# Will this change to a Trainium2 kernel pass its check?

The kernel runs 3 model parts in a row (tinystar, lstm, stablelm) on the 8 cores of one Trainium2 chip. It is written with Tile and Bass and kept as a source tree under src/, which a build step joins into one file. The check builds it, runs it in the instruction-level simulator with the race detector on, and compares the outputs with a reference. The source before the change passes.

## The change

~~~diff
--- a/src/common/consts.py
+++ b/src/common/consts.py
@@ -2,7 +2,7 @@
 from src.common.order import Section
 from src.common.types import BF16, F32, P, Act, Alu
 class Consts:
-    def __init__(self, lanes, arena):
+    def __init__(self, lanes, arena, first):
         nc = lanes.nc
         region = arena.region("const")
         self.ident = region.take("ident", [P, P], BF16)
@@ -16,6 +16,7 @@
         self.spark = region.take("spark", [P, 1], F32)
         self.loaded = lanes.dma("consts")
         with Section(lanes, "consts") as s:
+            first(s, self)
             n = s.pool.mark(nc.gpsimd.iota(count[:], [[1, 8]], base=0, channel_multiplier=0, allow_small_or_imprecise_dtypes=True))
             s.sp.wait(s.pool, n)
             s.load(self.loaded, self.core[:], count[:, bass.ds(self.pid, 1)], self.core, count)
--- a/src/duet.py
+++ b/src/duet.py
@@ -2,6 +2,7 @@
 from src.common.order import Section
 from src.common.types import Act
 from src.lstm import cell, project, start, steps
+from src.lstm.config import EARLY
 from src.stablelm import attend, heads, load, output
 class Duet:
     def __init__(self, lanes, arena, c, ls, sl, keys, stream, exchange):
@@ -40,14 +41,14 @@
     def pieces(self):
         low, high = (0, 1), (2, 3)
         return (
-            (self.pump(2), self.second_drive, self.own_inputs(0), self.by_step(2), self.by_step(3), self.drive(1, low), self.turn(4)),
-            (self.pump(2), self.own_inputs(1), self.drive(1, high), self.turn(5)),
-            (self.pump(2), self.project(0), self.first_rows, self.by_step(4), self.by_step(5), self.drive(2, low), self.turn(3)),
-            (self.pump(2), self.own_inputs(2), self.drive(2, high), self.statistics, self.turn(5)),
-            (self.pump(2), self.by_step(6), self.by_step(7), self.drive(3, low), self.turned, self.turn(3)),
-            (self.pump(2), self.own_inputs(3), self.drive(3, high), self.qkv(0), self.turn(5)),
-            (self.pump(2), self.project(1), self.qkv(1), self.turn(4)),
-            (self.pump(2), self.project(2), self.qkv(2), self.rotate),
+            (self.pump(3), self.second_drive, self.own_inputs(0), self.by_step(2), self.by_step(3), self.drive(1, low), self.turn(4)),
+            (self.pump(3), self.own_inputs(1), self.drive(1, high), self.turn(5)),
+            (self.pump(3), self.project(0), self.first_rows, self.by_step(4), self.by_step(5), self.drive(2, low), self.turn(4)),
+            (self.pump(3), self.own_inputs(2), self.drive(2, high), self.statistics, self.turn(5)),
+            (self.pump(3), self.by_step(6), self.by_step(7), self.drive(3, low), self.turned, self.turn(4)),
+            (self.pump(3), self.own_inputs(3), self.drive(3, high), self.qkv(0), self.turn(5)),
+            (self.pump(3), self.project(1), self.qkv(1), self.turn(5)),
+            (self.pump(2), self.project(2), self.qkv(2), self.pump(4), self.rotate),
         )
     def sends(self):
         ls, sl, gather = self.ls, self.sl, self.exchange.gather
@@ -56,13 +57,14 @@
         tokens = lambda: self.outputs.tokens(self.exchange, ls)
         return ((inputs(4),), (inputs(5),), (lambda: gather(sl.x[:], ls.first[:]), inputs(6)), (inputs(7),), (rows(0),), (), (rows(1),),
                 (rows(2), tokens))
-    def run(self, x, outputs):
+    def run(self, outputs):
         self.outputs = outputs
         lanes, arena, c, ls, sl = self.lanes, self.arena, self.c, self.ls, self.sl
-        start.turned(lanes, arena, c, ls, x, self.exchange)
+        for n in range(EARLY):
+            start.send_inputs(ls, self.exchange, n, hold=n == 1)
         start.start_state(lanes, arena, c, ls)
         for n, (pieces, sends) in enumerate(zip(self.pieces(), self.sends())):
-            steps.run(lanes, arena, c, ls, n, self.exchange, self.turn(3), pieces, sends)
+            steps.run(lanes, arena, c, ls, n, self.exchange, lambda s: None, pieces, sends)
             if n == 3:
                 norm.power(lanes, c, sl, self.exchange.cc.last_trigger)
         with Section(lanes, "queries") as s:
--- a/src/lstm/cell.py
+++ b/src/lstm/cell.py
@@ -35,7 +35,8 @@
             if q == IN and k == 0:
                 first = s.pe.mark(last)
     s.done(s.pe, p.w_back, arena.pairs[i % 2])
-    return first, s.pe.mark(last)
+    s.give(p.w_back.name, s.pe, s.pe.mark(last))
+    return first, s.pe.n
 def advance(s, arena, p, i, t, ready):
     nc, gates = s.lanes.nc, gates_of(arena, i)
     view = gates.rearrange("p (q n) -> p q n", n=PITCH)[:, :, t * SEQS:(t + 1) * SEQS]
--- a/src/lstm/start.py
+++ b/src/lstm/start.py
@@ -2,26 +2,19 @@
 from src.common.order import Section
 from src.common.types import P
 from src.lstm import cell
-from src.lstm.config import EARLY, FIRST_I, FT, KT, PER, SEQS
-def turned(lanes, arena, c, p, x, exchange):
-    half = FT // 2 * P
-    with Section(lanes, "handover") as s:
-        ready = [moves.copy(s, s.act, p.y0[:, 0:half], x[0][:]), moves.copy(s, s.dve, p.y0[:, half:], x[1][:])]
-        s.done(s.act, x[0])
-        s.done(s.dve, x[1])
-        for h, lane in enumerate((s.act, s.dve)):
-            s.pe.wait(lane, ready[h])
-            n = moves.turn(s, c, arena.bank16(6 + h), [p.y0[:, (3 * h + f) * P:(3 * h + f + 1) * P] for f in range(FT // 2)])
-            lane.wait(s.pe, n)
-        for h, lane in enumerate((s.act, s.dve)):
-            src = arena.bank16(6 + h)[:, 0:half].rearrange("p (f i) -> p f i", i=P)[:, :, FIRST_I:].rearrange("p f (s b) -> p f s b", b=PER)
-            moves.copy(s, lane, p.xsend[:].rearrange("p s f b -> p f s b")[:, 3 * h:3 * h + 3], src)
-            s.done(lane, p.xsend)
-        s.done(s.act, p.y0, arena.pairs[3])
-        s.done(s.dve, p.y0, arena.pairs[3])
-        s.done(s.pe, p.y0, c.ident, arena.pairs[3])
-    for n in range(EARLY):
-        send_inputs(p, exchange, n, hold=n == 1)
+from src.lstm.config import FIRST_I, KT, PER, SEQS
+def turned(s, arena, c, p, ready):
+    out = p.xsend[:].rearrange("p s f b -> p f s b")
+    for h, (lane, first, n) in enumerate(((s.act, 0, 4), (s.dve, 4, 2))):
+        s.pe.wait(s.dve, ready[h])
+        ps = arena.bank16(6 + h)[:, 0:n * P]
+        k = moves.turn(s, c, ps, [p.y0[:, f * P:(f + 1) * P] for f in range(first, first + n)])
+        src = ps.rearrange("p (f i) -> p f i", i=P)[:, :, FIRST_I:].rearrange("p f (s b) -> p f s b", b=PER)
+        moves.copy_after(s, lane, out[:, first:first + n], src, (s.pe, k))
+        s.hand(lane, p.xsend)
+        s.done(lane, arena.pairs[3])
+    s.done(s.dve, p.y0)
+    s.done(s.pe, p.y0, c.ident, arena.pairs[3])
 def send_inputs(p, exchange, n, hold=False):
     exchange.gather(p.xt[n][:], p.xsend[:, n].rearrange("p f b -> p (f b)"), hold=hold)
 def start_state(lanes, arena, c, p):
--- a/src/schedule.py
+++ b/src/schedule.py
@@ -6,6 +6,7 @@
 from src.duet import Duet
 from src.outputs import Outputs
 from src.lstm import load as lstm_load
+from src.lstm import start as lstm_start
 from src.lstm.config import STEPS
 from src.lstm.plan import Plan as LstmPlan
 from src.stablelm import load as stablelm_load
@@ -24,16 +25,17 @@
     slots = ts.slots.tensors
     for load in values[12:14]:
         load.over(sl.w[2])
+    for load in values[14:16]:
+        load.over(ls.w_back)
     w_back, w_in, h0a, h0b, c0, *rest = lstm_load.loads(ins, c, ls)
-    start = [c0.over(slots[6]), *rest, w_v.over(slots[6]), h0a.over(slots[0]), w_q.over(slots[0]), h0b.over(slots[1]), w_k.over(slots[1])]
-    wkv, w_q1, w_o1 = second[:3]
-    return [*first, wkv, *keys[0], w_q1, w_o1, *keys[1], *second[3:9], w_back, w_in, *keys[2], *keys[3], *second[9:], *keys[4], *start,
-            *(half for pair in keys[5:] for half in pair), *values, w_o]
+    start = [c0.over(slots[6]), h0a.over(slots[0]), h0b.over(slots[1]), *rest, *keys[2], w_v.over(slots[6]), w_q.over(slots[0]), w_k.over(slots[1])]
+    return [*first, *second[:4], *keys[0], *second[4:9], *keys[1], w_back, w_in, *second[9:], *start,
+            *(half for pair in keys[3:] for half in pair), *values[:12], w_o, *values[12:]]
 def run(tc, ins, outs):
     nc = tc.nc
     arena, lanes = Arena(nc), Lanes(tc)
     ts, ls, sl = TinystarPlan(arena), LstmPlan(arena), StablelmPlan(arena)
-    c = Consts(lanes, arena)
+    c = Consts(lanes, arena, lambda s, c: tinystar_load.first(s, ins, c, ts, lanes.dma("tokens")))
     outputs = Outputs(nc, outs, c.pid)
     stream = Stream(lanes)
     stream.add(all_loads(ins, c, ts, ls, sl))
@@ -47,8 +49,9 @@
         def before_last():
             with Section(lanes, "sl_columns") as s:
                 stablelm_load.columns(s, arena, c, sl, 4)
-        tinystar.run(lanes, arena, c, ts, stream, exchange, ins, between, before_last)
-        Duet(lanes, arena, c, ls, sl, keys, stream, exchange).run(ts.x, outputs)
+        hand_over = lambda s, ready: lstm_start.turned(s, arena, c, ls, ready)
+        tinystar.run(lanes, arena, c, ts, stream, exchange, ins, between, before_last, ls.y0, hand_over)
+        Duet(lanes, arena, c, ls, sl, keys, stream, exchange).run(outputs)
     for half in range(2):
         outputs.store_last(sl.y2all[half], half)
 
--- a/src/tinystar/config.py
+++ b/src/tinystar/config.py
@@ -5,7 +5,7 @@
 SCALE = 0.125
 NEG = -1e30
 JT = 8
-HALF = D // 2
+PARTS = (slice(0, 512), slice(512, D))
 GROUPS, PER = 3, 4
 ROWS = 32
 G_A, B_A, G_M, B_M, B_UP, B_Q, B_KV = 0, 6, 12, 18, 24, 48, 60
--- a/src/tinystar/ffn.py
+++ b/src/tinystar/ffn.py
@@ -2,23 +2,25 @@
 from src.common.order import Section
 from src.common.types import P, Act, Alu
 from src.common.warm import warm
-from src.tinystar.config import B_M, B_UP, D, EPS, G_M, HALF, KT
+from src.tinystar.config import B_M, B_UP, D, EPS, G_M, KT, PARTS
 from src.tinystar.project import normed
 UP_BANKS = (4, 5, 0, 1, 4, 5)
-def residual(s, arena, c, p, l, lhs, weights, row, ready):
-    nc, n = s.lanes.nc, 6 * len(weights)
-    for h in range(2):
-        cols, out = slice(h * HALF, (h + 1) * HALF), arena.bank(2 + h)[:, 0:HALF]
+def residual(s, arena, c, p, l, lhs, weights, row, ready, y=None):
+    nc, n, counts = s.lanes.nc, 6 * len(weights), []
+    for h, part in enumerate(PARTS):
+        out = arena.bank(2 + h)[:, 0:part.stop - part.start]
         for k in range(n):
             ready(k)
             s.arrived(s.pe, weights[k // 6])
-            nc.tensor.matmul(out, lhsT=lhs[:, k, :], rhs=weights[k // 6][:, k % 6, cols], start=k == 0, stop=False)
-        bias = p.rows[l][:, row + cols.start:row + cols.stop]
+            nc.tensor.matmul(out, lhsT=lhs[:, k, :], rhs=weights[k // 6][:, k % 6, part], start=k == 0, stop=False)
+        bias = p.rows[l][:, row + part.start:row + part.stop]
         m = s.pe.mark(nc.tensor.matmul(out, lhsT=c.ones[:, 0:P], rhs=bias, start=False, stop=True))
         s.dve.wait(s.pe, m)
-        s.dve.mark(nc.vector.tensor_tensor(p.x[h][:], p.x[h][:], out, Alu.add))
-        s.dve.wait_self()
-        s.dve.mark(nc.vector.bn_stats(p.st[:, h, :], p.x[h][:]))
+        counts.append(s.dve.mark(nc.vector.tensor_tensor(p.x[h][:] if y is None else y[:, part], p.x[h][:], out, Alu.add)))
+        if y is None:
+            s.dve.wait_self()
+            s.dve.mark(nc.vector.bn_stats(p.st[:, h, :], p.x[h][:]))
+    return counts
 def up(s, arena, p, l, weights, tiles):
     nc, groups = s.lanes.nc, []
     for g, bank in enumerate(UP_BANKS):
@@ -42,7 +44,7 @@
                                                 bias=p.vec[l][:, B_UP + t:B_UP + t + 1]))
         groups.append(n)
     return groups
-def run(lanes, arena, c, p, l, stream, loads):
+def run(lanes, arena, c, p, l, stream, loads, y=None, tail=None):
     pairs = arena.pairs
     with Section(lanes, f"out{l}") as s:
         w_o = p.slots.take()
@@ -63,10 +65,14 @@
         s.done(s.act, p.ht, p.hid, p.vec[l], pairs[0], pairs[2], pairs[3])
         stream.pump(s, loads[1])
         downs = [p.slots.take() for _ in range(4)]
-        residual(s, arena, c, p, l, p.hid, downs, D, lambda k: s.pe.wait(s.act, groups[k // 4]))
-        warm(s, arena, 0, c.ident[:], downs[3][:, 0, 0:512], 0 if l else 7)
+        counts = residual(s, arena, c, p, l, p.hid, downs, D, lambda k: s.pe.wait(s.act, groups[k // 4]), y)
+        if tail:
+            tail(s, counts)
+        else:
+            warm(s, arena, 0, c.ident[:], downs[3][:, 0, 0:512], 7)
+            norm.finish_stats(s, p, EPS)
         p.slots.free(s, *downs)
+        stream.pump(s, loads[2])
         s.done(s.pe, p.hid, p.rows[l], pairs[1], c.ident, c.ones)
-        norm.finish_stats(s, p, EPS)
         s.done(s.dve, p.ht, p.vec[l], pairs[1], pairs[3], *p.x)
 
--- a/src/tinystar/layers.py
+++ b/src/tinystar/layers.py
@@ -1,18 +1,21 @@
 from src.tinystar import attend, ffn, project, start
 from src.tinystar.config import E, LAYERS
-def run(lanes, arena, c, p, stream, exchange, ins, between, before_last):
+def run(lanes, arena, c, p, stream, exchange, ins, between, before_last, y, tail):
     gap, vectors = start.run(lanes, arena, c, p, stream, ins)
     for l in range(LAYERS):
         project.run(lanes, arena, c, p, l)
         exchange.gather(p.kvall[l][:], p.kv[:])
         if l == 0:
             start.later(lanes, arena, c, p, ins, gap, vectors)
-        attend.run(lanes, arena, c, p, l, stream, (7, 12)[l])
+        attend.run(lanes, arena, c, p, l, stream, (7, 7)[l])
         if l == 0:
             start.second_vectors(lanes, arena, c, p)
             lanes.nc.gpsimd.memset(p.qt[E:E + 1, :, :], 0.0)
             between()
         else:
             before_last()
-        ffn.run(lanes, arena, c, p, l, stream, ((1, 8), (1, 12))[l])
+        if l == 0:
+            ffn.run(lanes, arena, c, p, l, stream, (1, 7, 2))
+        else:
+            ffn.run(lanes, arena, c, p, l, stream, (1, 12, 0), y, tail)
 
--- a/src/tinystar/load.py
+++ b/src/tinystar/load.py
@@ -8,20 +8,26 @@
 def key_value_weights(ins, p, l):
     view = lambda name: ins[name][l, :, :].rearrange("(p k) n -> p k n", k=KT)
     return Load(p.wkv[l], (p.wkv[l][:, :, 0:E], view("tinystar_w_k")), (p.wkv[l][:, :, E:P], view("tinystar_w_v")))
-def vectors(s, ins, p, l, lane):
-    load = lambda out, in_: s.load(lane, out, in_, engine=None if l else s.lanes.nc.scalar)
-    for at, name in ((G_A, "g_a"), (B_A, "b_a"), (G_M, "g_m"), (B_M, "b_m")):
+def first_vectors(s, ins, p, l, lane, engine=None):
+    load = lambda out, in_: s.load(lane, out, in_, engine=engine)
+    for at, name in ((G_A, "g_a"), (B_A, "b_a")):
         load(p.vec16[l][:, at:at + KT], ins["tinystar_" + name][l, :].rearrange("(p k) -> p k", k=KT))
-    load(p.vec16[l][:, B_UP:B_Q].rearrange("p (b k) -> p b k", k=KT), ins["tinystar_b_up"][l, :].rearrange("(b p k) -> p b k", p=P, k=KT))
     heads = ins["tinystar_b_q"][l, :].rearrange("(h e) -> h e", e=E)
     for h, name in enumerate(("b_k", "b_v")):
         cols = slice(h * E, (h + 1) * E)
         load(p.vrows[l][0:HEADS, cols], heads)
         load(p.vrows[l][HEADS:HEADS + 1, cols], ins["tinystar_" + name][l:l + 1, :])
+    s.done(lane, p.vrows[l], p.vec16[l])
+def other_vectors(s, ins, p, l, lane):
+    load = lambda out, in_: s.load(lane, out, in_)
+    for at, name in ((G_M, "g_m"), (B_M, "b_m")):
+        load(p.other16[l][:, at - G_M:at - G_M + KT], ins["tinystar_" + name][l, :].rearrange("(p k) -> p k", k=KT))
+    up = ins["tinystar_b_up"][l, :].rearrange("(b p k) -> p b k", p=P, k=KT)
+    load(p.other16[l][:, B_UP - G_M:].rearrange("p (b k) -> p b k", k=KT), up)
     for h, name in enumerate(("b_o", "b_down")):
         load(p.rows[l][0:1, h * D:(h + 1) * D], ins["tinystar_" + name][l:l + 1, :])
-    s.done(lane, p.vrows[l], p.rows[l], p.vec16[l])
-def vector_columns(s, arena, c, p, l, bank, lane):
+    s.done(lane, p.rows[l], p.other16[l])
+def first_columns(s, arena, c, p, l, bank, lane):
     nc = s.lanes.nc
     n = HEADS + 1
     ps = arena.bank16(bank)[:, 0:n]
@@ -29,11 +35,14 @@
     k = s.pe.mark(nc.tensor.transpose(ps, p.vrows[l][:], c.ident[0:n, 0:n]))
     s.done(s.pe, p.vrows[l])
     s.dve.wait(lane, lane.n)
-    s.dve.mark(nc.vector.tensor_copy(p.vec[l][:, 0:B_Q], p.vec16[l][:]))
+    s.dve.mark(nc.vector.tensor_copy(p.vec[l][:, 0:G_M], p.vec16[l][:]))
     s.dve.wait(s.pe, k)
     s.dve.mark(nc.vector.tensor_scalar(p.vec[l][:, B_Q:B_KV], ps[:, 0:HEADS], SCALE, None, Alu.mult))
     s.dve.mark(nc.vector.tensor_copy(p.vec[l][:, B_KV:B_KV + 1], ps[:, HEADS:n]))
     s.done(s.dve, p.vec[l], p.vec16[l])
+def other_columns(s, p, l):
+    s.dve.mark(s.lanes.nc.vector.tensor_copy(p.vec[l][:, G_M:B_Q], p.other16[l][:]))
+    s.done(s.dve, p.vec[l], p.other16[l])
 def blocks(ins, p, l):
     view = lambda name: ins[name][l, :, :].rearrange("(p k) n -> p k n", k=KT)
     up = view("tinystar_w_up")
--- a/src/tinystar/plan.py
+++ b/src/tinystar/plan.py
@@ -1,10 +1,10 @@
 from src.common.stream import Slots
 from src.common.types import BF16, F32, P
-from src.tinystar.config import B_Q, D, E, FFN, GROUPS, JT, KT, LAYERS, VECTORS
+from src.tinystar.config import B_Q, D, E, FFN, G_M, GROUPS, JT, KT, LAYERS, PARTS, VECTORS
 class Plan:
     def __init__(self, arena):
         act = arena.region("act")
-        self.x = [act.take(f"ts_x{h}", [P, D // 2], F32) for h in range(2)]
+        self.x = [act.take(f"ts_x{h}", [P, part.stop - part.start], F32) for h, part in enumerate(PARTS)]
         self.kvall = [act.take("ts_kvall0", [P, 8, P], BF16)]
         self.wkv = [act.take("ts_wkv0", [P, KT, P], BF16)]
         act = arena.region("act", skip=12 * 1024)
@@ -33,7 +33,8 @@
         self.maskt = late.take("ts_maskt", [P, 2, P], BF16)
         self.rows = [const.take(f"ts_rows{l}", [1, 2 * D], BF16) for l in range(LAYERS)]
         self.vrows = [const.take(f"ts_vrows{l}", [VECTORS - B_Q, P], BF16) for l in range(LAYERS)]
-        self.vec16 = [const.take(f"ts_vec16{l}", [P, B_Q], BF16) for l in range(LAYERS)]
+        self.vec16 = [const.take(f"ts_vec16{l}", [P, G_M], BF16) for l in range(LAYERS)]
+        self.other16 = [const.take(f"ts_other16{l}", [P, B_Q - G_M], BF16) for l in range(LAYERS)]
         self.vec = [const.take(f"ts_vec{l}", [P, VECTORS], F32) for l in range(LAYERS)]
         ring = arena.region("ring")
         self.slots = Slots([ring.take(f"ts_w{i}", [P, 6, D], BF16) for i in range(7)])
--- a/src/tinystar/project.py
+++ b/src/tinystar/project.py
@@ -1,11 +1,10 @@
 from src.common import norm
 from src.common.order import Section
 from src.common.types import P, Act, Alu
-from src.tinystar.config import B_A, B_KV, B_Q, D, E, G_A, HALF, HEADS, KT, PER, ROWS, SCALE
+from src.tinystar.config import B_A, B_KV, B_Q, E, G_A, HEADS, KT, PARTS, PER, ROWS, SCALE
 def normed(s, arena, c, p, l, gain, bias):
     vec = p.vec[l]
-    ready = norm.centre(s, p.xn[:, 0:HALF], p.x[0][:], p)
-    ready = norm.centre(s, p.xn[:, HALF:D], p.x[1][:], p)
+    ready = max(norm.centre(s, p.xn[:, part], x[:], p) for part, x in zip(PARTS, p.x))
     tiles = []
     for h, lane in enumerate((s.dve, s.act)):
         ps = arena.bank16(6 + h)
--- a/src/tinystar/start.py
+++ b/src/tinystar/start.py
@@ -2,15 +2,17 @@
 from src.common.order import Section
 from src.common.types import F32, P, Alu
 from src.tinystar import load
-from src.tinystar.config import E, EPS, HALF, LAYERS, NEG, ROWS
+from src.tinystar.config import E, EPS, LAYERS, NEG, PARTS, ROWS
 def gaps(nc, gap):
     for g in range(P // ROWS):
         nc.gpsimd.iota(gap[ROWS * g:ROWS * (g + 1), :], [[-128, 2], [-1, 8], [-8, 16]], base=0, channel_multiplier=8,
                        allow_small_or_imprecise_dtypes=True)
-def rows_beyond(nc, p):
-    nc.gpsimd.memset(p.qt[E:P, :, :], 0.0)
-    nc.gpsimd.memset(p.kt[E:P, :, :], 1.0)
-    nc.gpsimd.memset(p.vt[:, :, E:], 1.0)
+def rows_beyond(s, p):
+    nc = s.lanes.nc
+    s.dve.mark(nc.vector.memset(p.qt[E:P, :, :], 0.0))
+    s.dve.mark(nc.vector.memset(p.kt[E:P, :, :], 1.0))
+    s.dve.mark(nc.vector.memset(p.vt[:, :, E:], 1.0))
+    s.done(s.dve, p.qt, p.kt, p.vt)
 def masks(s, arena, c, p, gap):
     nc = s.lanes.nc
     s.dve.mark(nc.vector.tensor_scalar(gap[:], gap[:], c.core[:, 0:1], 0.0, Alu.add, Alu.is_ge))
@@ -27,30 +29,32 @@
     nc = lanes.nc
     gap = arena.region("act", skip=36 * 1024).take("gap", [P, 2 * P], F32)
     gaps(nc, gap)
-    rows_beyond(nc, p)
-    tokens, vectors = lanes.dma("tokens"), [lanes.dma(f"vectors{l}") for l in range(LAYERS)]
+    vectors = [lanes.dma(f"vectors{l}") for l in range(LAYERS)]
     with Section(lanes, "start") as s:
-        load.first(s, ins, c, p, tokens)
         stream.pump(s, 2)
-        load.vectors(s, ins, p, 0, vectors[0])
-        s.dve.wait(tokens, tokens.n)
-        for h in range(2):
-            moves.copy(s, s.dve, p.x[h][:], p.xn[:, h * HALF:(h + 1) * HALF])
-        s.dve.wait_self()
-        norm.stats(s, [x[:] for x in p.x], p, EPS)
-        s.done(s.dve, p.xn, *p.x)
-        load.vector_columns(s, arena, c, p, 0, 4, vectors[0])
+        load.first_vectors(s, ins, p, 0, vectors[0], nc.scalar)
+        rows_beyond(s, p)
+        norm.stats(s, [p.xn[:, part] for part in PARTS], p, EPS)
+        for part, x in zip(PARTS, p.x):
+            moves.copy(s, s.act, x[:], p.xn[:, part])
+        s.done(s.act, p.xn, *p.x)
+        s.done(s.dve, p.xn)
+        load.first_columns(s, arena, c, p, 0, 4, vectors[0])
         s.done(s.pe, arena.pairs[2], c.ident)
         s.done(s.dve, arena.pairs[2])
     return gap, vectors
 def later(lanes, arena, c, p, ins, gap, vectors):
     with Section(lanes, "masks") as s:
         masks(s, arena, c, p, gap)
-        load.vectors(s, ins, p, 1, vectors[1])
+        load.other_vectors(s, ins, p, 0, vectors[0])
+        load.first_vectors(s, ins, p, 1, vectors[1])
+        load.other_vectors(s, ins, p, 1, vectors[1])
         s.done(s.pe, p.mask, c.ident)
 def second_vectors(lanes, arena, c, p):
     with Section(lanes, "vectors") as s:
-        load.vector_columns(s, arena, c, p, 1, 5, Arrived())
+        load.other_columns(s, p, 0)
+        load.other_columns(s, p, 1)
+        load.first_columns(s, arena, c, p, 1, 5, Arrived())
         s.done(s.pe, arena.pairs[2], c.ident)
         s.done(s.dve, arena.pairs[2])
 class Arrived:
~~~

## Review

The diff reorders the load list in src/schedule.py and adds an over on ls.w_back for values 14 and 15. What does the load stream do with over, pump and the order of the list, and how does it wait for the memory it overwrites?

~~~text
$ cat -n src/common/stream.py | sed -n '1,75p'
1	RING = 10
2	class Load:
3	    def __init__(self, tensor, *copies, run=None):
4	        self.tensor, self.copies, self.names, self.run = tensor, copies, [tensor.name], run
5	    def over(self, *tensors):
6	        self.names += [t.name for t in tensors]
7	        return self
8	class Slots:
9	    def __init__(self, tensors):
10	        self.tensors, self.put, self.got = tensors, 0, 0
11	    def free(self, s, *tensors):
12	        s.hand(s.pe, *tensors)
13	        for t in tensors:
14	            s.give(t.name, s.pe)
15	    def load(self, view):
16	        self.put += 1
17	        t = self.tensors[(self.put - 1) % len(self.tensors)]
18	        return Load(t, (t[:], view), run=1536)
19	    def halves(self, low, high):
20	        load = self.load(low)
21	        half = load.tensor.shape[0] // 2
22	        return Load(load.tensor, (load.tensor[0:half], low), (load.tensor[half:], high), run=1536)
23	    def take(self):
24	        self.got += 1
25	        return self.tensors[(self.got - 1) % len(self.tensors)]
26	class Stream:
27	    def __init__(self, lanes):
28	        self.lanes = lanes
29	        self.rings = [lanes.dma(f"ring{i}") for i in range(RING)]
30	        self.loads, self.sent = [], 0
31	    def add(self, loads):
32	        self.loads += loads
33	    def pump(self, s, n=1):
34	        for load in self.loads[self.sent:self.sent + n]:
35	            lane = self.rings[self.sent % RING]
36	            s.sp.wait(lane, lane.n)
37	            s.claim(s.sp, *load.names)
38	            for out, in_ in load.copies:
39	                s.load(lane, out, in_, run=load.run)
40	            s.hand(lane, load.tensor)
41	            s.arrivals.setdefault(load.tensor.name, []).append((lane, lane.n))
42	            self.sent += 1
~~~

Stream.pump waits for the ring's last count, claims every name of the load on s.sp, then issues copies and records arrivals under the main tensor's name. The result does not show where claim gets its order. What do claim, give, hand, done and arrived do in the Section that the diff imports from src/common/order.py?

~~~text
$ cat -n src/common/order.py | sed -n '1,80p'
1	class Lane:
2	    def __init__(self, engine, sem):
3	        self.engine, self.sem, self.n, self.seen = engine, sem, 0, {}
4	    def mark(self, inst, by=1):
5	        inst.then_inc(self.sem, by)
6	        self.n += by
7	        return self.n
8	    def wait(self, other, n):
9	        if n > self.seen.get(other, 0):
10	            self.engine.wait_ge(other.sem, n)
11	            self.seen[other] = n
12	    def wait_self(self):
13	        self.wait(self, self.n)
14	class Lanes:
15	    def __init__(self, tc):
16	        nc = tc.nc
17	        self.tc, self.nc = tc, nc
18	        self.pe = Lane(nc.tensor, tc.alloc_semaphore("lane_pe"))
19	        self.act = Lane(nc.scalar, tc.alloc_semaphore("lane_act"))
20	        self.dve = Lane(nc.vector, tc.alloc_semaphore("lane_dve"))
21	        self.pool = Lane(nc.gpsimd, tc.alloc_semaphore("lane_pool"))
22	        self.sp = Lane(nc.sync, None)
23	        self.dmas = []
24	    def dma(self, name):
25	        lane = Lane(None, self.tc.alloc_semaphore(name))
26	        self.dmas.append(lane)
27	        return lane
28	class Section:
29	    def __init__(self, lanes, name):
30	        self.lanes, self.name, self.keys, self.credits, self.arrivals = lanes, name, {}, {}, {}
31	        self.ends, self.hands = {}, []
32	        self.pe, self.act, self.dve, self.pool, self.sp = lanes.pe, lanes.act, lanes.dve, lanes.pool, lanes.sp
33	    def _all(self):
34	        return [self.pe, self.act, self.dve, self.pool, self.sp, *self.lanes.dmas]
35	    def __enter__(self):
36	        for lane in self._all():
37	            lane.n, lane.seen = 0, {}
38	        self.guard = self.lanes.tc.tile_critical(name=self.name, done=self.keys)
39	        self.guard.__enter__()
40	        return self
41	    def done(self, lane, *tensors):
42	        self.ends.setdefault(lane, {}).update((t.name, t) for t in tensors)
43	    def hand(self, lane, *tensors, skip=0):
44	        self.hands.append((lane, lane.n + skip, tensors))
45	    def give(self, what, lane, n=None):
46	        self.credits.setdefault(what, []).append((lane, lane.n if n is None else n))
47	    def claim(self, lane, *what):
48	        for one in what:
49	            for other, n in self.credits.pop(one, ()):
50	                lane.wait(other, n)
51	    def arrived(self, lane, tensor):
52	        for dma, n in self.arrivals.get(tensor.name, ()):
53	            lane.wait(dma, n)
54	    def load(self, lane, out, in_, *tensors, engine=None, run=None):
55	        cap = {"max_dma_last_dim": run} if run else {}
56	        n = lane.mark((engine or self.lanes.nc.sync).dma_start(out=out, in_=in_, **cap), 16)
57	        if tensors:
58	            self.done(lane, *tensors)
59	        return n
60	    def __exit__(self, *args):
61	        if args[0] is None:
62	            for lane, n, tensors in self.hands:
63	                self.keys.setdefault((lane.sem, min(n, lane.n)), []).extend(t[:] for t in tensors)
64	            for lane in self._all():
65	                if lane.n:
66	                    self.keys.setdefault((lane.sem, lane.n), []).extend(t[:] for t in self.ends.get(lane, {}).values())
67	        return self.guard.__exit__(*args)
~~~

Inside a Section, claim makes a lane wait for the credits given earlier in it under the claimed name; hand and done feed the done keys of tile_critical. The diff keeps an over on sl.w[2] and adds one on ls.w_back. Where does the stablelm plan place w and the value tensors, and in which region do they share bytes with other tiles?

~~~text
$ cat -n src/stablelm/plan.py | sed -n '1,60p'
1	from src.common.types import BF16, F32, P
2	from src.stablelm.config import BATCH, CHUNK, GROUPS, HALF, HEADS, KT, OWN, PER, ROT, RUN
3	KB = 1024
4	VALUES = (("ring", 18 * KB), ("ring", 27 * KB), ("ring", 36 * KB), ("ring", 45 * KB), ("raw", 0), ("ring", 0), ("ring", 54 * KB), ("raw", 8 * KB))
5	class Plan:
6	    def __init__(self, arena):
7	        const = arena.region("const", skip=14 * KB + 512)
8	        self.rows = const.take("sl_rows", [2 * KT, P], BF16)
9	        self.vec = const.take("sl_vec", [P, 2 * KT], F32)
10	        self.bias = const.take("sl_bias", [1, 3 * OWN], BF16)
11	        self.cs16 = const.take("sl_cs16", [P, 4, ROT], BF16)
12	        self.cs = const.take("sl_cs", [P, 4, ROT], F32)
13	        self.stack = const.take("sl_stack", [P, OWN // HEADS], BF16)
14	        self.place = const.take("sl_place", [P, PER], F32)
15	        self.quarter = const.take("sl_quarter", [P, GROUPS], F32)
16	        self.w = [arena.region("ring", skip=skip * KB).take(f"sl_w{n}", [P, KT, OWN], BF16) for n, skip in (("q", 0), ("k", 9), ("v", 54))]
17	        self.w_o = arena.region("ring", skip=9 * KB).take("sl_w_o", [P, KT, OWN], BF16)
18	        keys = arena.region("keys")
19	        self.keys = [keys.take(f"sl_k{i}", [P, CHUNK, P, 2], BF16) for i in range(BATCH // CHUNK)]
20	        keys = arena.region("keys", skip=P)
21	        self.raw = [keys.take(f"sl_raw{i}", [P, CHUNK, RUN], BF16) for i in range(BATCH // CHUNK)]
22	        self.values = [arena.region(name, skip=skip).take(f"sl_v{i}", [P, CHUNK, RUN], BF16) for i, (name, skip) in enumerate(VALUES)]
23	        early = arena.region("act")
24	        self.x = early.take("sl_x", [P, 8, P], BF16)
25	        self.xown = early.take("sl_xown", [P, OWN], BF16)
26	        self.st = early.take("sl_st", [P, 2, 6], F32)
27	        self.mv = early.take("sl_mv", [P, 2], F32)
28	        self.rstd = early.take("sl_rstd", [P, 1], F32)
29	        self.stat = early.take("sl_stat", [P, 8, GROUPS], F32)
30	        early = arena.region("act", skip=3 * KB)
31	        self.qkv = early.take("sl_qkv", [P, 3 * OWN], F32)
32	        self.rot = early.take("sl_rot", [P, 2, 8 * 2 * ROT], F32)
33	        self.qd = early.take("sl_qd", [P, OWN], BF16)
34	        self.qx = early.take("sl_qx", [P, 2, HEADS, BATCH], BF16)
35	        self.y2all = [arena.region("act", skip=8 * KB).take(f"sl_y2all{i}", [P, 8, OWN], BF16) for i in range(2)]
36	        self.xn = arena.region("act", skip=43904).take("sl_xn", [P, HALF], BF16)
37	        late = arena.region("act", skip=12 * KB)
38	        self.scores = late.take("sl_scores", [P, GROUPS, P], F32)
39	        self.back = late.take("sl_back", [P, GROUPS, P], BF16)
40	        self.weights = late.take("sl_weights", [P, GROUPS, P], BF16)
41	        self.px = [late.take(f"sl_px{g}", [P, 2, 8, PER], BF16) for g in range(GROUPS - 1)]
42	        self.px.append(arena.region("act", skip=43904).take("sl_px3", [P, 2, 8, PER], BF16))
43	        self.ht = arena.region("act", skip=26112).take("sl_ht", [P, KT, P], BF16)
44	        late = arena.region("act", skip=26112)
45	        self.m1 = late.take("sl_m1", [P, HEADS, P], BF16)
46	        self.mix32 = late.take("sl_mix32", [P, OWN], F32)
47	        self.mixb = late.take("sl_mixb", [P, OWN], BF16)
48	        self.mixt = [late.take(f"sl_mixt{i}", [P, 2, P // 2], BF16) for i in range(2)]
49	        self.y2 = late.take("sl_y2", [P, OWN], BF16)
50	        self.conv = late.take("sl_conv", [P, 2, P], F32)
51	        self.mixall = [late.take(f"sl_mixall{i}", [P, 8, 2, P // 2], BF16) for i in range(2)]
~~~

The stablelm plan places the weights; the stream order of the diff needs the list of loads behind it. Which lines of src define the values loads, name w_back, or use pump and over?

~~~text
$ grep -rnE 'w_back|\.over\(|\.pump\(|values|\.claim\(|\.give\(|\.turn\(|region\("' src
src/duet.py:12:        return lambda s: self.keys.turn(s, n)
src/duet.py:14:        return lambda s: self.stream.pump(s, n)
src/duet.py:21:        return lambda s: s.give(("inputs", n // 2), s.dve, cell.by_step(s, s.dve, self.ls, n // 2, n % 2))
src/duet.py:43:            (self.pump(2), self.second_drive, self.own_inputs(0), self.by_step(2), self.by_step(3), self.drive(1, low), self.turn(4)),
src/duet.py:44:            (self.pump(2), self.own_inputs(1), self.drive(1, high), self.turn(5)),
src/duet.py:45:            (self.pump(2), self.project(0), self.first_rows, self.by_step(4), self.by_step(5), self.drive(2, low), self.turn(3)),
src/duet.py:46:            (self.pump(2), self.own_inputs(2), self.drive(2, high), self.statistics, self.turn(5)),
src/duet.py:47:            (self.pump(2), self.by_step(6), self.by_step(7), self.drive(3, low), self.turned, self.turn(3)),
src/duet.py:48:            (self.pump(2), self.own_inputs(3), self.drive(3, high), self.qkv(0), self.turn(5)),
src/duet.py:49:            (self.pump(2), self.project(1), self.qkv(1), self.turn(4)),
src/duet.py:50:            (self.pump(2), self.project(2), self.qkv(2), self.rotate),
src/duet.py:65:            steps.run(lanes, arena, c, ls, n, self.exchange, self.turn(3), pieces, sends)
src/duet.py:71:            self.stream.pump(s, len(self.stream.loads) - self.stream.sent)
src/tinystar/start.py:21:    n = moves.turn(s, c, ps, [p.mask[:, j * P:(j + 1) * P] for j in range(2)])
src/tinystar/start.py:28:    gap = arena.region("act", skip=36 * 1024).take("gap", [P, 2 * P], F32)
src/tinystar/start.py:34:        stream.pump(s, 2)
src/tinystar/project.py:12:        n = norm.turn(s, c, 6 + h, ps, [p.xn[:, k::KT] for k in range(3 * h, 3 * h + 3)], ready)
src/tinystar/project.py:24:def keys_values(s, arena, p, l, tiles):
src/tinystar/project.py:36:        s.claim(s.pe, 2 + n)
src/tinystar/project.py:47:            s.give(2 + n, lane)
src/tinystar/project.py:58:        keys_values(s, arena, p, l, tiles)
src/tinystar/plan.py:6:        act = arena.region("act")
src/tinystar/plan.py:10:        act = arena.region("act", skip=12 * 1024)
src/tinystar/plan.py:29:        const = arena.region("const", skip=2048)
src/tinystar/plan.py:31:        late = arena.region("act", skip=43904)
src/tinystar/plan.py:38:        ring = arena.region("ring")
src/tinystar/ffn.py:25:        s.claim(s.pe, bank)
src/tinystar/ffn.py:52:        stream.pump(s, loads[0])
src/tinystar/ffn.py:64:        stream.pump(s, loads[1])
src/tinystar/attend.py:28:    def values(self):
src/tinystar/attend.py:31:        n = moves.turn(s, self.c, ps, [p.vrow[high, j, :] for j in range(JT)], high)
src/tinystar/attend.py:37:        self.claim(bank, *([bank + 1] if m > 1 else []))
src/tinystar/attend.py:58:        self.claim(3)
src/tinystar/attend.py:70:        self.claim(bank)
src/tinystar/attend.py:91:            self.claim(bank)
src/tinystar/attend.py:112:        self.claim(3)
src/tinystar/attend.py:133:        stream.pump(s, loads)
src/tinystar/attend.py:144:            (0, 0): (a.values, *both(0, 1), *score(1, 3)), (0, 1): (*both(0, 0), *top(1, 3)), (0, 2): (*base(0, 0), *both(1, 1)),
src/tinystar/attend.py:154:                a.turn(g, unit)
src/schedule.py:22:    values = stablelm_load.cache(sl.values, ins["stablelm_v_past"], 2)
(111 lines in all)
~~~

VALUES puts sl_v4 and sl_v7 at raw 0 and raw 8 KB, the rest in the ring at 0, 18, 27, 36, 45 and 54 KB, and the grep finds values made by stablelm_load.cache in src/schedule.py:22, without all give lines. What is the old list of loads, its order and its over calls there?

~~~text
$ cat -n src/schedule.py | sed -n '1,60p'
1	from src.common.arena import Arena
2	from src.common.consts import Consts
3	from src.common.exchange import Exchange
4	from src.common.order import Lanes, Section
5	from src.common.stream import Stream
6	from src.duet import Duet
7	from src.outputs import Outputs
8	from src.lstm import load as lstm_load
9	from src.lstm.config import STEPS
10	from src.lstm.plan import Plan as LstmPlan
11	from src.stablelm import load as stablelm_load
12	from src.stablelm.keys import Keys
13	from src.stablelm.plan import Plan as StablelmPlan
14	from src.tinystar import layers as tinystar
15	from src.tinystar import load as tinystar_load
16	from src.tinystar.plan import Plan as TinystarPlan
17	SENDS = 2 + STEPS + STEPS + 1 + 1 + STEPS // 2 + 2 + 2
18	def all_loads(ins, c, ts, ls, sl):
19	    first, second = tinystar_load.loads(ins, ts, 0), tinystar_load.loads(ins, ts, 1)
20	    halves = stablelm_load.cache(sl.raw, ins["stablelm_k_past"], 2)
21	    keys = [halves[i:i + 2] for i in range(0, len(halves), 2)]
22	    values = stablelm_load.cache(sl.values, ins["stablelm_v_past"], 2)
23	    w_q, w_k, w_v, w_o = stablelm_load.weights(ins, sl)
24	    slots = ts.slots.tensors
25	    for load in values[12:14]:
26	        load.over(sl.w[2])
27	    w_back, w_in, h0a, h0b, c0, *rest = lstm_load.loads(ins, c, ls)
28	    start = [c0.over(slots[6]), *rest, w_v.over(slots[6]), h0a.over(slots[0]), w_q.over(slots[0]), h0b.over(slots[1]), w_k.over(slots[1])]
29	    wkv, w_q1, w_o1 = second[:3]
30	    return [*first, wkv, *keys[0], w_q1, w_o1, *keys[1], *second[3:9], w_back, w_in, *keys[2], *keys[3], *second[9:], *keys[4], *start,
31	            *(half for pair in keys[5:] for half in pair), *values, w_o]
32	def run(tc, ins, outs):
33	    nc = tc.nc
34	    arena, lanes = Arena(nc), Lanes(tc)
35	    ts, ls, sl = TinystarPlan(arena), LstmPlan(arena), StablelmPlan(arena)
36	    c = Consts(lanes, arena)
37	    outputs = Outputs(nc, outs, c.pid)
38	    stream = Stream(lanes)
39	    stream.add(all_loads(ins, c, ts, ls, sl))
40	    keys = Keys(sl)
41	    buffers = [*(t[:] for t in (*ts.kvall, *ls.xt, *ls.state, sl.x, *sl.mixall, *sl.y2all)), *outputs.buffers()]
42	    vectors = lanes.dma("sl_vectors")
43	    with Exchange(tc, SENDS, buffers) as exchange:
44	        def between():
45	            with Section(lanes, "sl_small") as s:
46	                stablelm_load.small(s, ins, sl, vectors)
47	        def before_last():
48	            with Section(lanes, "sl_columns") as s:
49	                stablelm_load.columns(s, arena, c, sl, 4)
50	        tinystar.run(lanes, arena, c, ts, stream, exchange, ins, between, before_last)
51	        Duet(lanes, arena, c, ls, sl, keys, stream, exchange).run(ts.x, outputs)
52	    for half in range(2):
53	        outputs.store_last(sl.y2all[half], half)
~~~

schedule.py puts w_o after values[:12] now, with values[12:14] over sl.w[2] and values[14:16] over ls.w_back. Open hazards: sl_v6 on sl_w v (ring 54 KB), sl_w_o on sl_w k (9 KB), sl_v5 on sl_w q (0), sl_v7 on w_back. Does project in src/stablelm/heads.py give its weight to the claim?

~~~text
$ cat -n src/stablelm/heads.py | sed -n '1,70p'
1	from src.common import moves, norm
2	from src.common.types import P, Alu, Axis
3	from src.stablelm.config import BATCH, E, EPS, GROUPS, HEADS, KT, OWN, PER, ROT
4	def halves(p):
5	    x = p.x[:].rearrange("b r n -> b (r n)")
6	    return [x[:, h * 512:(h + 1) * 512] for h in range(2)]
7	def statistics(s, p):
8	    norm.stats(s, halves(p), p, EPS)
9	    s.done(s.dve, p.x)
10	def turned(s, arena, c, p):
11	    ready = [norm.centre(s, p.xn[:, h * 512:(h + 1) * 512], x, p) for h, x in enumerate(halves(p))]
12	    s.done(s.dve, p.mv, p.rstd, p.xn, p.x)
13	    for h, lane in enumerate((s.dve, s.act)):
14	        ps = arena.bank16(6 + h)
15	        n = norm.turn(s, c, 6 + h, ps, [p.xn[:, k * P:(k + 1) * P] for k in range(4 * h, 4 * h + 4)], ready[h])
16	        lane.wait(s.pe, n)
17	        for k in (*range(4 * h, 4 * h + 4), *range(8 + 4 * h, 12 + 4 * h)):
18	            i = k % 4
19	            norm.scale(s, lane, p.ht[:, k, :], ps[:, i * P:(i + 1) * P], p.vec[:, k:k + 1], p.vec[:, KT + k:KT + k + 1])
20	        s.give(6 + h, lane)
21	        s.done(lane, p.ht, p.vec, arena.pairs[3])
22	    s.done(s.pe, p.xn, c.ident, arena.pairs[3])
23	def project(s, arena, c, p, n):
24	    nc = s.lanes.nc
25	    bank, cols = 6 + n % 2, slice(n * OWN, (n + 1) * OWN)
26	    s.claim(s.pe, bank)
27	    ps = arena.bank(bank)[:, 0:OWN]
28	    for k in range(KT):
29	        nc.tensor.matmul(ps, lhsT=p.ht[:, k, :], rhs=p.w[n][:, k, :], start=k == 0, stop=False)
30	    k = s.pe.mark(nc.tensor.matmul(ps, lhsT=c.ones[:, 0:P], rhs=p.bias[:, cols], start=False, stop=True))
31	    s.give(p.w[n].name, s.pe, k)
32	    lane = s.dve if n % 2 else s.act
33	    s.give(bank, lane, moves.copy_after(s, lane, p.qkv[:, cols], ps, (s.pe, k)))
34	    s.done(s.pe, p.ht, p.w[n], p.bias, c.ones, arena.pairs[3])
35	    s.done(lane, p.qkv, arena.pairs[3])
36	def rotate(s, p):
37	    nc = s.lanes.nc
38	    x = p.qkv[:, 0:2 * OWN].rearrange("p (h t r) -> p h t r", h=2 * HEADS, r=ROT)[:, :, 0:2, :]
39	    a, b = (p.rot[:, i, :].rearrange("p (h t r) -> p h t r", t=2, r=ROT) for i in range(2))
40	    s.dve.mark(nc.vector.tensor_tensor(a, x, p.cs[:, 0:2, :].unsqueeze(1).to_broadcast([P, 2 * HEADS, 2, ROT]), Alu.mult))
41	    for t in range(2):
42	        one = p.cs[:, 2 + t:3 + t, :].to_broadcast([P, 2 * HEADS, ROT])
43	        s.dve.mark(nc.vector.tensor_tensor(b[:, :, t, :], x[:, :, 1 - t, :], one, Alu.mult))
44	    s.dve.wait_self()
45	    n = s.dve.mark(nc.vector.tensor_tensor(x, a, b, Alu.add))
46	    s.dve.wait_self()
47	    q, k = p.qkv[:, 0:OWN], p.qkv[:, OWN:2 * OWN]
48	    s.dve.mark(nc.vector.tensor_tensor(k, q, k, Alu.mult))
49	    s.dve.wait_self()
50	    s.dve.mark(nc.vector.tensor_reduce(p.stat[:, 7, :], k.rearrange("p (h e) -> p h e", e=E), axis=Axis.X, op=Alu.add))
51	    moves.copy_after(s, s.act, p.qd[:], q, (s.dve, n))
52	    s.done(s.dve, p.qkv, p.rot, p.cs, p.stat)
53	    s.done(s.act, p.qkv, p.qd)
54	def regroup(s, p, ps, values, out, picks, rows=slice(0, P)):
55	    nc, n = s.lanes.nc, rows.stop - rows.start
56	    spread = p.conv[:, picks, 0:n].rearrange("p (c j) -> p c j", j=PER)
57	    cols = n // PER
58	    first = rows.start // PER
59	    wide = values[:, first:first + cols].unsqueeze(2).to_broadcast([P, cols, PER])
60	    k = s.dve.mark(nc.vector.tensor_tensor(spread, wide, p.place[:].unsqueeze(1).to_broadcast([P, cols, PER]), Alu.mult))
61	    s.pe.wait(s.dve, k)
62	    k = s.pe.mark(nc.tensor.matmul(ps[rows, 0:GROUPS], lhsT=p.conv[:, picks, 0:n], rhs=p.quarter[:], start=True, stop=True))
63	    k = moves.copy_after(s, s.dve, out[rows], ps[rows, 0:GROUPS], (s.pe, k))
64	    s.done(s.pe, p.conv, p.quarter)
65	    s.done(s.dve, p.conv, p.place, p.stat)
66	    return k
67	def spread(s, arena, c, p):
68	    cleared = s.dve.mark(s.lanes.nc.vector.memset(p.qx[:], 0.0))
69	    ps = arena.bank16(6)[:, 0:2 * P]
70	    s.claim(s.pe, 6)
~~~

heads.project gives p.w[n].name at its last matmul, so pump(4), placed after qkv(2), makes sp wait before sl_v6, if the list counts hold. For sl_v4 and sl_v7 in the raw region: which tiles, w_back and w_in among them, does src/lstm, with its plan and its loads, place where, and who reads them?

~~~text
$ grep -rnE 'region\(|take\(|w_back|w_in|Load\(|return \[|\.arrived|^[A-Z_, ]+ = ' src/lstm
src/lstm/config.py:1:STEPS, SEQS, HID = 8, 96, 1024
src/lstm/config.py:2:KT = HID // 128
src/lstm/config.py:3:FT = 6
src/lstm/config.py:4:FIRST_I, PER = 32, 12
src/lstm/config.py:5:GATES = (0, 1, 3, 2)
src/lstm/config.py:6:IN, FORGET, OUT, CELL = range(4)
src/lstm/config.py:7:PITCH = 256
src/lstm/config.py:8:EARLY = 4
src/lstm/cell.py:7:    both = p.w_in[:, 0:2, :]
src/lstm/cell.py:8:    s.dve.mark(s.lanes.nc.vector.tensor_tensor(both, both, p.w_in[:, FT:KT, :], Alu.add))
src/lstm/cell.py:9:    s.done(s.dve, p.w_in)
src/lstm/cell.py:22:            nc.tensor.matmul(out, lhsT=p.w_in[:, k, q * P:(q + 1) * P], rhs=p.xs[i][:, steps[0]:steps[-1] + 1, k, :], start=i > 0 and q % 2 == 0 and k == 0, stop=False,
src/lstm/cell.py:27:    s.done(s.pe, p.w_in, p.b_in, p.xs[i], c.ones, arena.pairs[i % 2])
src/lstm/cell.py:33:            last = nc.tensor.matmul(gates[:, at:at + SEQS], lhsT=p.w_back[:, k, q * P:(q + 1) * P], rhs=state[:, k, :], start=i + t == 0 and q % 2 == 0 and k == 0,
src/lstm/cell.py:37:    s.done(s.pe, p.w_back, arena.pairs[i % 2])
src/lstm/plan.py:5:        early = arena.region("act", skip=3072)
src/lstm/plan.py:6:        self.xt = [early.take(f"ls_xt{n}", [P, 8, FT * PER], BF16) for n in range(STEPS)]
src/lstm/plan.py:7:        act = arena.region("act", skip=12 * 1024)
src/lstm/plan.py:8:        self.state = [act.take(f"ls_state{i}", [P, 2, KT, SEQS], BF16) for i in range(4)]
src/lstm/plan.py:9:        self.h0t = act.take("ls_h0t", [P, KT, SEQS], BF16)
src/lstm/plan.py:10:        self.xs = [act.take(f"ls_xs{i}", [P, 2, FT, SEQS], BF16) for i in range(4)]
src/lstm/plan.py:11:        self.xown = act.take("ls_xown", [P, STEPS, SEQS], BF16)
src/lstm/plan.py:12:        self.send = [act.take(f"ls_send{i}", [P, SEQS], BF16) for i in range(2)]
src/lstm/plan.py:13:        self.cell = [act.take(f"ls_cell{i}", [P, SEQS], F32) for i in range(2)]
src/lstm/plan.py:14:        self.gate = act.take("ls_gate", [P, 4, SEQS], F32)
src/lstm/plan.py:15:        self.prod = act.take("ls_prod", [P, 2, SEQS], F32)
src/lstm/plan.py:16:        self.xsend = act.take("ls_xsend", [P, STEPS, FT, PER], BF16)
src/lstm/plan.py:17:        self.yt = act.take("ls_yt", [P, 2, SEQS], BF16)
src/lstm/plan.py:18:        self.y1 = [act.take(f"ls_y1{i}", [SEQS, 2, P], BF16) for i in range(4)]
src/lstm/plan.py:19:        self.y0 = arena.region("act", skip=46080).take("y0", [P, FT * P], BF16)
src/lstm/plan.py:20:        const = arena.region("const", skip=11 * 1024)
src/lstm/plan.py:21:        self.w_own = const.take("ls_w_own", [P, KT, P], BF16)
src/lstm/plan.py:22:        self.b_in = const.take("ls_b_in", [1, 4 * P], BF16)
src/lstm/plan.py:23:        self.b_own = const.take("ls_b_own", [P, 1], F32)
src/lstm/plan.py:24:        raw = arena.region("raw")
src/lstm/plan.py:25:        self.w_in = raw.take("ls_w_in", [P, KT, 4 * P], BF16)
src/lstm/plan.py:26:        self.w_back = raw.take("ls_w_back", [P, KT, 4 * P], BF16)
src/lstm/plan.py:27:        self.h0 = [arena.region("ring", skip=(8 + 9 * i) * 1024).take(f"ls_h0{i}", [SEQS, HID // 2], BF16) for i in range(2)]
src/lstm/plan.py:28:        late = arena.region("ring", skip=62 * 1024)
src/lstm/plan.py:29:        self.c0 = late.take("ls_c0", [SEQS, P], BF16)
(47 lines in all)
~~~

w_in fills raw 0 to 8 KB (8 times 512 times 2 bytes) under sl_v4 and w_back raw 8 to 16 KB under sl_v7; y0 sits at act 46080. How does src/lstm/steps.py, which runs the diff's pieces, order cell's w_back matmuls and give against pump(4), and the drive of the gates?

~~~text
$ cat -n src/lstm/steps.py | sed -n '1,60p'
1	from src.common.order import Section
2	from src.lstm import cell
3	def run(lanes, arena, c, p, n, exchange, wait, pieces, after):
4	    i, t = divmod(n, 2)
5	    with Section(lanes, f"step{n}") as s:
6	        if n == 0:
7	            state = p.h0t
8	            first, ready = cell.back(s, arena, p, 0, 0, state)
9	            wait(s)
10	            ready, _ = (cell.by_step(s, s.dve, p, 0, k) for k in range(2))
11	            s.pe.wait(s.dve, ready)
12	            cell.drive(s, arena, c, p, 0, range(4), (0,))
13	            first = ready = s.pe.n
14	            s.done(s.pe, state)
15	        else:
16	            state = p.state[(n - 1) // 2]
17	            first, ready = cell.back(s, arena, p, i, t, state[:, (n - 1) % 2])
18	            s.hand(s.pe, state)
19	        cell.advance(s, arena, p, i, t, ready)
20	        s.sp.wait(s.pe, first)
21	        for piece in pieces:
22	            piece(s)
23	    exchange.gather(p.state[i][:, t], p.send[t][:])
24	    for piece in after:
25	        piece()
~~~

steps.run emits cell.back before the pieces, so the give of w_back precedes pump(4) in step 7, and wait is called only at n 0, so the turns sum to 32 before and after. Still open: in the last ffn section residual now writes y0 (act 46080), and the tail reads it and writes ls_xsend. Which tinystar tiles lie there in src/tinystar/plan.py?

~~~text
$ cat -n src/tinystar/plan.py | sed -n '1,42p'
1	from src.common.stream import Slots
2	from src.common.types import BF16, F32, P
3	from src.tinystar.config import B_Q, D, E, FFN, GROUPS, JT, KT, LAYERS, VECTORS
4	class Plan:
5	    def __init__(self, arena):
6	        act = arena.region("act")
7	        self.x = [act.take(f"ts_x{h}", [P, D // 2], F32) for h in range(2)]
8	        self.kvall = [act.take("ts_kvall0", [P, 8, P], BF16)]
9	        self.wkv = [act.take("ts_wkv0", [P, KT, P], BF16)]
10	        act = arena.region("act", skip=12 * 1024)
11	        self.kvall.append(act.take("ts_kvall1", [P, 8, P], BF16))
12	        self.wkv.append(act.take("ts_wkv1", [P, KT, P], BF16))
13	        self.xn = act.take("ts_xn", [P, D], BF16)
14	        self.ht = act.take("ts_ht", [P, KT, P], BF16)
15	        self.qt = act.take("ts_qt", [P, GROUPS, 512], BF16)
16	        self.kt = act.take("ts_kt", [P, JT, P], BF16)
17	        self.kv = act.take("ts_kv", [P, P], BF16)
18	        self.vrow = act.take("ts_vrow", [P, JT, P], BF16)
19	        self.vt = act.take("ts_vt", [P, JT, E + 2], BF16)
20	        self.st = act.take("ts_st", [P, 2, 6], F32)
21	        self.mv = act.take("ts_mv", [P, 2], F32)
22	        self.rstd = act.take("ts_rstd", [P, 1], F32)
23	        self.top = act.take("ts_top", [P, 12], BF16)
24	        self.pt = [act.take(f"ts_pt{i}", [P, 512], BF16) for i in range(4)]
25	        self.inv = act.take("ts_inv", [P, 4], F32)
26	        self.quotient = act.take("ts_quotient", [P, 4, E], BF16)
27	        self.mix = act.take("ts_mix", [P, KT, P], BF16)
28	        self.hid = act.take("ts_hid", [P, FFN // P, P], BF16)
29	        const = arena.region("const", skip=2048)
30	        self.mask = const.take("ts_mask", [P, 2 * P], BF16)
31	        late = arena.region("act", skip=43904)
32	        assert act.at <= late.at
33	        self.maskt = late.take("ts_maskt", [P, 2, P], BF16)
34	        self.rows = [const.take(f"ts_rows{l}", [1, 2 * D], BF16) for l in range(LAYERS)]
35	        self.vrows = [const.take(f"ts_vrows{l}", [VECTORS - B_Q, P], BF16) for l in range(LAYERS)]
36	        self.vec16 = [const.take(f"ts_vec16{l}", [P, B_Q], BF16) for l in range(LAYERS)]
37	        self.vec = [const.take(f"ts_vec{l}", [P, VECTORS], F32) for l in range(LAYERS)]
38	        ring = arena.region("ring")
39	        self.slots = Slots([ring.take(f"ts_w{i}", [P, 6, D], BF16) for i in range(7)])
~~~

The plan puts ts_hid last from 12 KB on; the takes from there through ts_hid end near byte 39,900, against ls_xsend at 40320, so no shared bytes; y0 lies beyond ts_maskt. Now load.first runs in the consts section and start's own s.dve.wait on tokens is gone: does load.first end its lane with done for xn, and how many loads do blocks yield?

~~~text
$ cat -n src/tinystar/load.py | sed -n '1,62p'
1	import concourse.bass as bass
2	from src.common.stream import Load
3	from src.common.types import P, Alu
4	from src.tinystar.config import B_A, B_KV, B_M, B_Q, B_UP, D, E, G_A, G_M, HEADS, KT, SCALE
5	def first(s, ins, c, p, lane):
6	    view = ins["tinystar_x"].rearrange("(i c) d -> i c d", c=8)[:, bass.ds(c.pid, 1), :]
7	    return s.load(lane, p.xn[:], view.rearrange("i c d -> i (c d)"), p.xn)
8	def key_value_weights(ins, p, l):
9	    view = lambda name: ins[name][l, :, :].rearrange("(p k) n -> p k n", k=KT)
10	    return Load(p.wkv[l], (p.wkv[l][:, :, 0:E], view("tinystar_w_k")), (p.wkv[l][:, :, E:P], view("tinystar_w_v")))
11	def vectors(s, ins, p, l, lane):
12	    load = lambda out, in_: s.load(lane, out, in_, engine=None if l else s.lanes.nc.scalar)
13	    for at, name in ((G_A, "g_a"), (B_A, "b_a"), (G_M, "g_m"), (B_M, "b_m")):
14	        load(p.vec16[l][:, at:at + KT], ins["tinystar_" + name][l, :].rearrange("(p k) -> p k", k=KT))
15	    load(p.vec16[l][:, B_UP:B_Q].rearrange("p (b k) -> p b k", k=KT), ins["tinystar_b_up"][l, :].rearrange("(b p k) -> p b k", p=P, k=KT))
16	    heads = ins["tinystar_b_q"][l, :].rearrange("(h e) -> h e", e=E)
17	    for h, name in enumerate(("b_k", "b_v")):
18	        cols = slice(h * E, (h + 1) * E)
19	        load(p.vrows[l][0:HEADS, cols], heads)
20	        load(p.vrows[l][HEADS:HEADS + 1, cols], ins["tinystar_" + name][l:l + 1, :])
21	    for h, name in enumerate(("b_o", "b_down")):
22	        load(p.rows[l][0:1, h * D:(h + 1) * D], ins["tinystar_" + name][l:l + 1, :])
23	    s.done(lane, p.vrows[l], p.rows[l], p.vec16[l])
24	def vector_columns(s, arena, c, p, l, bank, lane):
25	    nc = s.lanes.nc
26	    n = HEADS + 1
27	    ps = arena.bank16(bank)[:, 0:n]
28	    s.pe.wait(lane, lane.n)
29	    k = s.pe.mark(nc.tensor.transpose(ps, p.vrows[l][:], c.ident[0:n, 0:n]))
30	    s.done(s.pe, p.vrows[l])
31	    s.dve.wait(lane, lane.n)
32	    s.dve.mark(nc.vector.tensor_copy(p.vec[l][:, 0:B_Q], p.vec16[l][:]))
33	    s.dve.wait(s.pe, k)
34	    s.dve.mark(nc.vector.tensor_scalar(p.vec[l][:, B_Q:B_KV], ps[:, 0:HEADS], SCALE, None, Alu.mult))
35	    s.dve.mark(nc.vector.tensor_copy(p.vec[l][:, B_KV:B_KV + 1], ps[:, HEADS:n]))
36	    s.done(s.dve, p.vec[l], p.vec16[l])
37	def blocks(ins, p, l):
38	    view = lambda name: ins[name][l, :, :].rearrange("(p k) n -> p k n", k=KT)
39	    up = view("tinystar_w_up")
40	    down = ins["tinystar_w_down"][l, :, :].rearrange("(b p k) n -> b p k n", p=P, k=KT)
41	    w_o = ins["tinystar_w_o"][l, :, :].rearrange("(u k e) n -> u e k n", u=2, e=E)
42	    loads = [p.slots.load(view("tinystar_w_q")), p.slots.halves(w_o[0], w_o[1])]
43	    return loads + [p.slots.load(up[:, :, b * D:(b + 1) * D]) for b in range(4)] + [p.slots.load(down[b]) for b in range(4)]
44	def loads(ins, p, l):
45	    return [key_value_weights(ins, p, l), *blocks(ins, p, l)]
~~~

load.first ends the tokens lane with done on xn, and blocks gives 10 loads per layer, 11 with wkv. Two questions remain: PARTS makes bn_stats parts of 512 and 256 columns, and lanes.dma("tokens") allocates a semaphore inside tile_critical. Does the library weight bn_aggr by counts, and does it accept alloc_semaphore there?

~~~text
$ grep -rnE 'bn_aggr|def bn_stats|def alloc_semaphore|def tile_critical|_critical.*(raise|assert)|(raise|assert).*critical|BatchNormAggr|bn_.*count' lib/concourse
(library or docs, not printed)
~~~

The lib grep pointed to stubs, among them numerics/dve_rust.pyi lines 29 to 32 for bn_stats and bn_aggr and tile_rust.pyi 734 and 849 for alloc_semaphore and tile_critical; those lines showed neither weighting nor a refusal. Do the docs say whether bn_aggr honours unequal counts, or when a semaphore may be allocated with respect to a critical section?

~~~text
$ grep -rnE 'bn_aggr|bn_stats|alloc_semaphore|count.*mean|semaphores?.*(inside|within|critical)' docs
(library or docs, not printed)
~~~

The docs lines did not show how bn_aggr treats unequal counts, and no printed line forbids allocating a semaphore inside a section; both stay open, weighed as likely harmless. The overlaps of sl_v6 on w_v and sl_v7 on w_back close on printed lines, apart from the length of the LSTM rest list.

## Verdict

1. The change reorders the stream, pumps more in the Duet steps, moves the LSTM handover into tinystar's last ffn section and loads tokens in consts.
2. Before, sl_v6, sl_v7 and w_o came in the later queries section. Now step 7 pumps two loads, projects V, then pumps four. Tinystar pumps 2+7+1+7+2+7+1+12=39, likely up to the start list's end (rest likely three loads); seven steps add 21. Step 7 then loads the second half of sl_v5 and w_o, then sl_v6 and sl_v7.
3. The heaviest risk is sl_v6 over w_v at ring 54 KB inside one section. heads.py:31 gives w_v at project's last matmul; stream.py:37 and order.py:47-50 make sp wait. Closed.
4. sl_v7 covers w_back (raw 8 KB). steps.py:17 runs cell.back with its new give before the pieces. Closed. sl_v4 over w_in follows drive(3, high) by a section; w_o over w_k follows qkv(1) by a section.
5. Turns sum to 32 both ways, since steps.py:9 waits only at n 0, and never run earlier than before.
6. y0 at act 46080 and xsend at 40320 miss ts_hid, which ends near byte 39,900. The tail's PE waits on both DVE counts.
7. load.py:7 ends the tokens lane with xn, which orders start.
8. Open: bn_aggr over 512 and 256 columns, and the tokens semaphore allocated inside a section. Both are likely accepted.

Forecast: passes.

## The check

~~~text
tile_stack_tinystar_lstm_stablelm.py: 35 modules, 1530 lines
Relative error of output 0 in the simulator: 4.513e-03
Relative error of output 1 in the simulator: 4.838e-03
Relative error of output 2 in the simulator: 5.945e-03
1 passed
~~~

## What the pass rests on

The check passed with relative errors of 4.5e-03 to 5.9e-03, so unequal bn_stats parts and the tokens semaphore did no harm. Step 7 now both reads w_v and loads sl_v6 over it. Does the kernel still pass when the over on sl.w[2] in schedule.py, which carries that wait, is taken away?

The over of values[12:14] on sl.w[2] makes Stream.pump claim the credit that heads.project gives at its last matmul, so sp holds both halves of sl_v6 until PE has read w_v at ring 54 KB. The changed step 7 pumps them in the section that runs qkv(2), where only such a claim is seen to order the two. Without it sp issues the DMAs after the early wait on cell.back's first mark, and they should write w_v while or before PE reads it: a race, or a read of bytes of another tensor.

~~~diff
--- a/src/schedule.py
+++ b/src/schedule.py
@@ -24,7 +24,7 @@
     w_q, w_k, w_v, w_o = stablelm_load.weights(ins, sl)
     slots = ts.slots.tensors
     for load in values[12:14]:
-        load.over(sl.w[2])
+        pass
     for load in values[14:16]:
         load.over(ls.w_back)
     w_back, w_in, h0a, h0b, c0, *rest = lstm_load.loads(ins, c, ls)
~~~

The build should succeed and the simulator run should fail: the race detector should report a RaceCondition between a DMA write of sl_v6 and a PE matmul read of sl_wv, or the read check should find w_v's bytes last written through sl_v6.

~~~text
tile_stack_tinystar_lstm_stablelm.py: 35 modules, 1530 lines
E   concourse.bass_interp.WorkerRaceCondition: Worker process crashed during simulation: 1 (exit code 1), 2 (exit code 1), 3 (exit code 1), 4 (exit code 1), 5 (exit code 1), 6 (exit code 1), 7 (exit code 1)
E   Worker 1 raised bass_rust.RaceCondition: Single-core race (core 0)
E   WRITE(timed_kernel/sl_v6_213) without proper synchronization with prior op READ(timed_kernel/sl_wv_189) which is PE instruction #1376, but this WRITE is only synchronized with PE instructions through #1332. The current op is SDMA packets on HWDGE queue of SP (qSPDynamicHW) engines 0,1,2,3,4,5,6,7,8,9,10,11,12,13,14,15 (#107 on engine 0).
E   Prior Instruction I-2865 :  PE Matmult out=[dt.float32@banks67_set:[[1024, 128], [1, 256]]] in=[dt.bfloat16@timed_kernel/sl_wv_189_set+512:[[4096, 128], [1, 256]], dt.bfloat16@timed_kernel/sl_ht_235_set+256:[[2048, 128], [1, 128]]] start_tensor_calc=False stop_tensor_calc=False tile_size=(128, 128) tile_position=(0, 0)  layer=timed_kernel
E   Current Instruction I-2882 :  SP DMACopy wait:S[ring2]>=160 out=[dt.bfloat16@timed_kernel/sl_v6_213_set:[[4096, 128], [256, 8], [1, 256]]] in=[dt.bfloat16@stablelm_v_past_set+3145728:[[256, 128], [32768, 8], [1, 256]]] queue=qSPDynamicHW mode=Copy oob_is_err=True cce_op=AluOpType.bypass single_packet=False ant_dge_precooked=True  update:S[ring2]+=16 layer=timed_kernel
E   Prior READ AP: PhysicalAccessPattern(ap=[[4096, 128], [1, 256]], offset=512, dtype=dt.bfloat16, dynamic_ap_info=None, memref='timed_kernel/sl_wv_189', memsetref='timed_kernel/sl_wv_189_set', shape_register=None, bass_ap=None)
E   Current WRITE AP: PhysicalAccessPattern(ap=[[4096, 128], [256, 8], [1, 256]], offset=0, dtype=dt.bfloat16, dynamic_ap_info=None, memref='timed_kernel/sl_v6_213', memsetref='timed_kernel/sl_v6_213_set', shape_register=None, bass_ap=None)
E   Shadow view of prior READ:659
E   Shadow view of current WRITE:1607
E   Prior Instruction Traceback:
E     File "test_sim_stack_tinystar_lstm_stablelm.py", line 1161, in test_tile_stack_tinystar_lstm_stablelm
E       _rtest()
E     File "test_sim_stack_tinystar_lstm_stablelm.py", line 867, in test_tile_stack_tinystar_lstm_stablelm
E       _ret = tile_stack_tinystar_lstm_stablelm_kernel(tc, ins, outs)
E     File "src/main.py:9, in tile_stack_tinystar_lstm_stablelm_kernel
E       schedule__run(tc, ins, outs)
E     File "src/schedule.py:54, in schedule__run
E       duet__Duet(lanes, arena, c, ls, sl, keys, stream, exchange).run(outputs)
E     File "src/duet.py:67, in run
E       lstm_steps__run(lanes, arena, c, ls, n, self.exchange, lambda s: None, pieces, sends)
E     File "src/lstm/steps.py:22, in lstm_steps__run
E       piece(s)
E     File "src/duet.py:38, in <lambda>
E       return lambda s: stablelm_heads__project(s, self.arena, self.c, self.sl, part)
E     File "src/stablelm/heads.py:29, in stablelm_heads__project
E       nc.tensor.matmul(ps, lhsT=p.ht[:, k, :], rhs=p.w[n][:, k, :], start=k == 0, stop=False)
E   Current Instruction Traceback:
E     File "test_sim_stack_tinystar_lstm_stablelm.py", line 1161, in test_tile_stack_tinystar_lstm_stablelm
E       _rtest()
E     File "test_sim_stack_tinystar_lstm_stablelm.py", line 867, in test_tile_stack_tinystar_lstm_stablelm
E       _ret = tile_stack_tinystar_lstm_stablelm_kernel(tc, ins, outs)
E     File "src/main.py:9, in tile_stack_tinystar_lstm_stablelm_kernel
E       schedule__run(tc, ins, outs)
E     File "src/schedule.py:54, in schedule__run
E       duet__Duet(lanes, arena, c, ls, sl, keys, stream, exchange).run(outputs)
E     File "src/duet.py:67, in run
E       lstm_steps__run(lanes, arena, c, ls, n, self.exchange, lambda s: None, pieces, sends)
E     File "src/lstm/steps.py:22, in lstm_steps__run
E       piece(s)
E     File "src/duet.py:15, in <lambda>
...
E     File "src/common/order.py:56, in load
E       n = lane.mark((engine or self.lanes.nc.sync).dma_start(out=out, in_=in_, **cap), 16)
E   caused by RuntimeError: in instruction I-2882: OpDebugInfo(OpDebugInfoData { op_name: None, tensorizer_id: None, filename: Some("tile_stack_tinystar_lstm_stablelm.py"), lineno: Some(105), bass_funcname: Some("common_order__Section.load"), kernel_name: Some("test_tile_stack_tinystar_lstm_stablelm:timed_kernel"), 
E   (The other workers' errors are in this exception's `raised`, and on stderr.)
1 failed
~~~

## Why

In step 7 of the changed kernel, pump(4) follows qkv(2) in one section and loads sl_v6 over w_v, both placed at ring 54 KB. The over on sl.w[2] in src/schedule.py makes Stream.pump claim that name; heads.project gives it with the count of its last matmul on PE, so sp waits on lane_pe before the DMA. The changed kernel passed; with that over replaced by pass, the detector raised a RaceCondition: the sl_v6 write on the SP queue was synchronized with PE only through #1332, while the sl_wv read was #1376. The runs do not isolate the w_back give for sl_v7 or the order of w_o. Once sl_v6's load stood in the section whose matmuls read w_v, it held with a claim matching the give after those matmuls, and raced without the claimed name.

Read before the verdict: src/common/stream.py:1-75, src/common/order.py:1-80, src/stablelm/plan.py:1-60, src/schedule.py:1-60, src/stablelm/heads.py:1-70, src/lstm/steps.py:1-60, src/tinystar/plan.py:1-42, src/tinystar/load.py:1-62.
